# Will this change to a Trainium2 kernel pass its check?

The kernel runs 3 model parts in a row (amd135, samvit, qwen05) on the 8 cores of one Trainium2 chip. It is written with Tile and Bass and kept as a source tree under src/, which a build step joins into one file. The check builds it, runs it in the instruction-level simulator with the race detector on, and compares the outputs with a reference. The source before the change passes.

## The change

~~~diff
--- a/src/amd135/attend.py
+++ b/src/amd135/attend.py
@@ -33,5 +33,5 @@
     softmax.mixed(k, 3 * r + 2, 2, 12 * r + 12)
     for g in range(GROUPS):
         for w in range(WINDOWS):
-            softmax.weights(k, 12 * r + 4 * g + w, columns.width(w))
+            softmax.weights(k, 12 * r + 4 * g + w, 128 - 32 * w, 32 if w == 1 else 0)
 
--- a/src/amd135/columns.py
+++ b/src/amd135/columns.py
@@ -2,7 +2,7 @@
 from src.common import softmax
 from src.common.pe import add
 HALVES = (slice(0, 64), slice(64, 128))
-PARTS = {0: [(0, 128)], 1: [(32, 64), (64, 128)], 2: [(64, 128)], 3: [(96, 128)]}
+FIRST = (0, 0, 64, 96)
 def scores(k, r, g, w):
     t, s, pe = k.t, k.s, k.pe
     m, n = 12 * r + 4 * g + w, 128 - 32 * w
@@ -27,7 +27,8 @@
     last.then_inc(s.st, 1)
 def values(k, r, g, w):
     t, s, pe = k.t, k.s, k.pe
-    m, n = 12 * r + 4 * g + w, 128 - 32 * w
+    m, lo = 12 * r + 4 * g + w, FIRST[w]
+    n = 128 - lo
     pe.wait_ge(s.ex, m + 1)
     if w == 0:
         pe.wait_ge(s.va, r + 1)
@@ -39,13 +40,9 @@
             hl = 2 * hd + a
             v0 = 65 * (4 * g + hl)
             for u in range(2):
-                for lo, hi in PARTS[w]:
-                    at = hd * 2 * n + u * n + lo - 32 * w
-                    lhsT = t.pT[:, m % 3, a, at : at + hi - lo]
-                    first = w == 0 and hl == 0 and u == 0
-                    out = t.bank(3)[lo:hi, 65 * hl : 65 * hl + 65]
-                    last = add(pe, out, lhsT, t.vg[:, 2 * w + u, v0 : v0 + 65], start=first, stop=w == 3 and hl == 3 and u == 1)
+                at = (2 * hd + u) * n
+                out = t.bank(3)[lo:128, 65 * hl : 65 * hl + 65]
+                first, end = w == 0 and hl == 0 and u == 0, w == 3 and hl == 3 and u == 1
+                last = add(pe, out, t.pT[:, m % 4, a, at : at + n], t.vg[:, 2 * w + u, v0 : v0 + 65], start=first, stop=end)
     last.then_inc(s.pvd, 1)
-def width(w):
-    return 4 * (128 - 32 * w)
 
--- a/src/common/arena.py
+++ b/src/common/arena.py
@@ -32,12 +32,12 @@
     ("mE", [2, 6], BF, None),
     ("mL", [6], BF, None),
     ("mT", [3, P], BF, None),
-    ("pT", [3, 2, 512], BF, None),
+    ("pT", [4, 2, 512], BF, None),
     ("rs4", [3, 4], F32, None),
     ("mix", [768], BF, None),
     ("mixT", [6, P], BF, None),
-    ("sg", [2, 512], BF, None),
-    ("hid", [2, 768], BF, None),
+    ("sg", [2, 512], BF, "@pT"),
+    ("hid", [2, 768], BF, "@pT+4096"),
     ("hidT", [24, P], BF, None),
     ("stat", [16], F32, None),
     ("lnst", [16], F32, None),
@@ -78,13 +78,14 @@
     ("yb", [7, 16], BF, "@pT+3904"),
     ("yo", [896], BF, "@pT+4160"),
     ("tabA", [384], F32, "@hidT"),
-    ("tabT", [640], F32, "@ra"),
     ("tabB", [512], F32, "@hidT+1536"),
     ("tq", [1], F32, "@hidT+3584"),
     ("vrow", [P], BF, "@hidT+3648"),
     ("cs2", [2, 32], BF, "@hidT+3904"),
     ("knock", [16], BF, "@hidT+4096"),
     ("knocks", [8, 16], BF, "@hidT+4160"),
+    ("tabT", [640], F32, "@ring+110592"),
+    ("vrow2", [P], BF, "@ring+113152"),
 ]
 BANKS = 8
 class Arena:
--- a/src/common/consts.py
+++ b/src/common/consts.py
@@ -2,11 +2,9 @@
 from concourse import bass
 from src.common.kinds import ALU, BF, CORES, F32, NEG, P
 VECS = [
-    ("amd135_g_a", 0, 0, 6), ("amd135_g_m", 0, 6, 6), ("amd135_g_a", 1, 12, 6), ("amd135_g_m", 1, 18, 6),
-    ("samvit_g_a", None, 24, 6), ("samvit_b_a", None, 30, 6), ("samvit_g_m", None, 36, 6), ("samvit_b_m", None, 42, 6),
-    ("samvit_b_q", None, 48, 6), ("samvit_b_k", None, 54, 6),
-    ("qwen05_g_a", None, 60, 7), ("qwen05_g_m", None, 67, 7), ("qwen05_b_q", None, 74, 7),
-    ("qwen05_b_k", None, 81, 1), ("qwen05_b_v", None, 82, 1),
+    ("samvit_g_a", 24, 6), ("samvit_b_a", 30, 6), ("samvit_g_m", 36, 6), ("samvit_b_m", 42, 6), ("samvit_b_q", 48, 6),
+    ("samvit_b_k", 54, 6), ("qwen05_g_a", 60, 7), ("qwen05_g_m", 67, 7), ("qwen05_b_q", 74, 7), ("qwen05_b_k", 81, 1),
+    ("qwen05_b_v", 82, 1),
 ]
 COS, NVEC = 83, 85
 BROWS = [("samvit_b_v", 0, 1), ("samvit_b_o", 1, 1), ("samvit_b_up", 2, 4), ("samvit_b_down", 6, 1)]
@@ -28,53 +26,66 @@
     return a, b, c, d
 def load(k):
     nc, t, ins = k.nc, k.t, k.ins
-    a, b, c, d = tables(nc)
-    me = nc.sync.partition_id()
+    a, b, c, k.tab_turn = tables(nc)
     x = ins["amd135_x"][:, :].rearrange("(j r i) f -> r j i f", r=CORES, i=16)
-    nc.sync.dma_start(t.xb[:], x[me])
-    me2 = nc.scalar.partition_id()
+    nc.sync.dma_start(t.xb[:], x[nc.sync.partition_id()])
     nc.scalar.dma_start(t.tabA[:], a[:, :])
+    for i, name in enumerate(("amd135_g_a", "amd135_g_m")):
+        nc.scalar.dma_start(t.vrow[12 * i : 12 * i + 12, :], ins[name][:, :].rearrange("l (n p) -> (l n) p", p=P))
+    me = nc.scalar.partition_id()
     for j, name in enumerate(("amd135_cos", "amd135_sin")):
         turn = ins[name][:, :].rearrange("(j r i) f -> r j i f", r=CORES, i=16)
-        nc.scalar.dma_start(t.cs2[:, j], turn[me2])
-    for name, layer, col, n in VECS:
-        src = ins[name][:] if layer is None else ins[name][layer]
-        nc.gpsimd.dma_start(t.vrow[col : col + n, :], src.rearrange("(n p) -> n p", p=P))
-    for i, name in enumerate(("qwen05_cos", "qwen05_sin")):
-        src = bass.AP(tensor=ins[name][:, :].tensor, offset=0, ap=[[32, 1], [0, 4], [1, 32]])
-        nc.gpsimd.dma_start(t.vrow[COS + i : COS + i + 1, :].rearrange("p (n e) -> p n e", n=4), src)
-    nc.scalar.dma_start(t.tabT[:], d[:, :])
+        nc.scalar.dma_start(t.cs2[:, j], turn[me])
+    nc.scalar.dma_start(t.tq[:], c[me])
     nc.scalar.dma_start(t.tabB[:], b[:, :].broadcast_to([P, 512]))
-    nc.scalar.dma_start(t.tq[:], c[me2])
-    nc.gpsimd.memset(t.brow[:], 0.0)
-    for name, row, n in BROWS:
-        nc.gpsimd.dma_start(t.brow[row : row + n, :], ins[name][:].rearrange("(n f) -> n f", f=768))
-    parity = nc.sync.partition_id() % 2
-    bias = ins["samvit_pos_bias"][:, :]
-    for a_half in range(2):
-        src = bass.AP(tensor=bias.tensor, offset=2047 * a_half + 896 - 128 * parity, ap=[[1, P], [4094, 6], [1, 256]])
-        nc.sync.dma_start(t.hank[:, a_half], src)
 def build(k):
     nc, t = k.nc, k.t
     v = nc.vector
+    v.tensor_copy(t.eye[:], t.tabA[:].rearrange("p (n f) -> p n f", n=3))
+    nc.tensor.transpose(t.bank16(7)[:, 0:24], t.vrow[0:24, :], t.eye[0:24, 0, 0:24])
     v.tensor_copy(t.x[:], t.xb[:])
-    v.tensor_copy(t.eye[:], t.tabA[:].rearrange("p (n f) -> p n f", n=3))
+    v.tensor_copy(t.vecs[:, 0:24], t.bank16(7)[:, 0:24])
     v.tensor_copy(t.cs[:, 0:2], t.cs2[:])
     v.tensor_scalar(t.cs[:, 2:4], t.cs2[:], 0.125, None, ALU.mult)
     v.tensor_scalar(t.mask[:], t.tabB[:].rearrange("p (r i) -> p r i", r=8), t.tq[:], NEG, ALU.is_gt, ALU.mult)
     v.tensor_copy(t.maskw[:].rearrange("p u (r i) -> p u r i", r=8), t.mask[:, :, 0:32].rearrange("p r (u i) -> p u r i", u=2))
+    nc.gpsimd.memset(t.stat[:, 15:16], -0.5)
+    nc.gpsimd.memset(t.vA[:], 1.0)
+    nc.gpsimd.memset(t.mT[:], 0.0)
+    nc.gpsimd.memset(t.pT[:, 1], 0.0)
+    nc.gpsimd.memset(t.ones[:], 1.0)
+    nc.gpsimd.memset(t.ones32[:], 1.0)
+    nc.gpsimd.memset(t.brow[:], 0.0)
+def load_later(k):
+    t, s, ins, sp = k.t, k.s, k.ins, k.sp
+    for name, col, n in VECS:
+        sp.dma_start(t.vrow2[col - 24 : col - 24 + n, :], ins[name][:].rearrange("(n p) -> n p", p=P)).then_inc(s.lc, 16)
+    for i, name in enumerate(("qwen05_cos", "qwen05_sin")):
+        src = bass.AP(tensor=ins[name][:, :].tensor, offset=0, ap=[[32, 1], [0, 4], [1, 32]])
+        dst = t.vrow2[COS - 24 + i : COS - 23 + i, :].rearrange("p (n e) -> p n e", n=4)
+        sp.dma_start(dst, src).then_inc(s.lc, 16)
+    sp.dma_start(t.tabT[:], k.tab_turn[:, :]).then_inc(s.lc, 16)
+    for name, row, n in BROWS:
+        sp.dma_start(t.brow[row : row + n, :], ins[name][:].rearrange("(n f) -> n f", f=768)).then_inc(s.lb, 16)
+    parity = sp.partition_id() % 2
+    bias = ins["samvit_pos_bias"][:, :]
+    for a in range(2):
+        src = bass.AP(tensor=bias.tensor, offset=2047 * a + 896 - 128 * parity, ap=[[1, P], [4094, 6], [1, 256]])
+        sp.dma_start(t.hank[:, a], src).then_inc(s.lb, 16)
+def build_later(k):
+    t, s, v = k.t, k.s, k.dve
+    k.pe.wait_ge(s.lc, 16 * (len(VECS) + 3))
+    columns = t.bank16(7)[:, 0 : NVEC - 24]
+    k.pe.wait_ge(s.qt, 1)
+    k.pe.transpose(columns, t.vrow2[0 : NVEC - 24, :], t.eye[0 : NVEC - 24, 0, 0 : NVEC - 24]).then_inc(s.lv2, 1)
+    v.wait_ge(s.lv2, 1)
+    v.tensor_copy(t.vecs[:, 24:NVEC], columns).then_inc(s.lv2, 1)
     v.tensor_copy(t.turn[:], t.tabT[:].rearrange("p (n f) -> p n f", n=5))
     own = t.eye[:, 1, 0:2].unsqueeze(1).broadcast_to([P, 7, 2])
     v.tensor_scalar(t.mnew[:].rearrange("p (g b) -> p g b", b=2), own, -NEG, NEG, ALU.mult, ALU.add)
-    nc.gpsimd.memset(t.ones[:], 1.0)
-    nc.gpsimd.memset(t.ones32[:], 1.0)
-    nc.gpsimd.memset(t.vA[:], 1.0)
-    nc.gpsimd.memset(t.mT[:], 0.0)
-    nc.gpsimd.memset(t.stat[:, 15:16], -0.5)
-    columns = t.bank16(7)[:, 0:NVEC]
-    nc.tensor.transpose(columns, t.vrow[0:NVEC, :], t.eye[0:NVEC, 0, 0:NVEC])
-    v.tensor_copy(t.vecs[:, 0:NVEC], columns)
-    v.tensor_scalar(t.vecs[:, 48:54], t.vecs[:, 48:54], 0.125, None, ALU.mult)
+    v.wait_ge(s.lv2, 2)
+    v.tensor_scalar(t.vecs[:, 48:54], t.vecs[:, 48:54], 0.125, None, ALU.mult).then_inc(s.lv2, 1)
+    k.pe.wait_ge(s.lv2, 2)
 def gain(k, col):
     return lambda c0, c1: k.t.vecs[:, col + c0 : col + c1].unsqueeze(2).broadcast_to([P, c1 - c0, P])
 
--- a/src/common/signals.py
+++ b/src/common/signals.py
@@ -6,6 +6,7 @@
 gu sg hid th hT2 dn
 xa lxa y0a ly0 y1a ly1
 pk lpk pv lpv bn
+lc lb lv2
 kn ck cka ckv hq lhq
 qp qa qd qg pga pgb lpg y2a ly2
 ea ev ep eg es
--- a/src/common/softmax.py
+++ b/src/common/softmax.py
@@ -1,6 +1,7 @@
 from src.common.kinds import ACT, ALU, P, X
 from src.common.pe import add
 RING = 3
+KEPT = 4
 def open_unit(k, n):
     if n >= RING:
         k.pe.wait_ge(k.s.mxf, n - RING + 1)
@@ -13,13 +14,14 @@
     half = slice(64 * a, 64 * a + 64)
     one = k.t.eye[half, 1, r : r + 1].broadcast_to([64, P])
     add(k.pe, out.rearrange("p (u n) -> p u n", u=copies), one, mT[half].unsqueeze(1).broadcast_to([64, copies, n]))
-def weights(k, m, width):
+def weights(k, m, n, at=0):
     t, s = k.t, k.s
     k.act.wait_ge(s.st, m + 1)
-    if m >= RING:
-        k.act.wait_ge(s.pvd, m - RING + 1)
-    src = t.pair(2 + m % 2)[:].rearrange("p (a n) -> p a n", a=2)[:, :, 0:width]
-    k.act.activation(t.pT[:, m % RING, :, 0:width], src, ACT.Exp).then_inc(s.ex, 1)
+    if m >= KEPT:
+        k.act.wait_ge(s.pvd, m - KEPT + 1)
+    src = t.pair(2 + m % 2)[:].rearrange("p (a n) -> p a n", a=2)[:, :, 0 : 4 * n].rearrange("p a (h n) -> p a h n", n=n)
+    out = t.pT[:, m % KEPT, :, 0 : 4 * (n + at)].rearrange("p a (h n) -> p a h n", n=n + at)[:, :, :, at:]
+    k.act.activation(out, src, ACT.Exp).then_inc(s.ex, 1)
 def open_columns(k, m):
     if m >= 2:
         k.pe.wait_ge(k.s.ex, m - 1)
--- a/src/common/stream.py
+++ b/src/common/stream.py
@@ -1,4 +1,7 @@
 from src.common.arena import RING
+def fill_all(k, first, loads, used):
+    for i, pieces in enumerate(loads):
+        fill(k, first + i, pieces, used[i])
 def fill(k, n, pieces, used):
     assert len(pieces) == 2
     if used is not None:
--- a/src/samvit/attend.py
+++ b/src/samvit/attend.py
@@ -65,7 +65,7 @@
             hl = 2 * hd + a
             v0 = 65 * (4 * g + hl)
             for u in range(2):
-                lhsT = t.pT[:, m % 3, a, 256 * hd + 128 * u :][:, 0:128]
+                lhsT = t.pT[:, m % 4, a, 256 * hd + 128 * u :][:, 0:128]
                 out_ = t.bank(3)[:, 65 * hl : 65 * hl + 65]
                 last = add(pe, out_, lhsT, t.vp[:, u, v0 : v0 + 65], start=hl == 0 and u == 0, stop=hl == 3 and u == 1)
     last.then_inc(s.pvd, 1)
@@ -88,5 +88,5 @@
     out.turned(k, ROUND, 0)
     softmax.mixed(k, 3 * ROUND + 2, 2, FIRST_COLUMNS + 3)
     for g in range(3):
-        softmax.weights(k, FIRST_COLUMNS + g, 512)
+        softmax.weights(k, FIRST_COLUMNS + g, 128)
 
--- a/src/schedule.py
+++ b/src/schedule.py
@@ -22,7 +22,7 @@
 from src.samvit import qkv as sam_qkv
 from src.samvit import swap
 AMD135 = """ring kg vg kt eye mask maskw vecs cs csr x xb hT ra rb kr qr kT vA qT mE mL mT pT rs4 mix mixT sg hid hidT stat
-xs"""
+xs brow hank turn mnew tabT vrow2"""
 SAMVIT = "ring eye vecs brow hank x xb hT kT vA qT mE mT pT rs4 mix mixT hid hidT stat lnst xs kp vp kn kpos xq"
 QWEN05 = """ring eye vecs turn ones ones32 mnew stat kpos xq pgh pgx yq qx qa qs qm qh qk qc qg qn vt ma mb mc nm d28 qw qwn rq qo
 ph px sq hq yp ys yb yo"""
@@ -32,22 +32,40 @@
     with k.tc.collective(replica_groups=[list(range(CORES))], shared_outs=[t.knocks[:]], sems=1) as cc:
         inc = cc.remote_dma_broadcast_einops(t.knocks[:], t.knock[:], remote_sem=cc.sems[0], repeat="R p f -> S p R f")
         cc.wait_inc(cc.sems[0], inc, acquire=[t.knocks[:]], block_collective=True)
+def feed(k):
+    s = k.s
+    used = [None] * RING + plan.used(s, 0) + plan.used(s, 1)
+    for r in range(LAYERS):
+        n, loads = LOADS * r, list(plan.loads(k, r))
+        stream.fill_all(k, n, loads[0:3], used[n:])
+        if r == 0:
+            consts.load_later(k)
+        k.sp.wait_ge((s.vr0, s.vr1)[r], 16)
+        stream.fill_all(k, n + 3, loads[3:], used[n + 3 :])
+    n = sam_config.FIRST_LOAD
+    stream.fill_all(k, n, list(sam_plan.loads(k))[0:3], used[n:])
+def feed_more(k):
+    s = k.s
+    used, n = plan.used(s, 1)[2:] + sam_plan.used(s), sam_config.FIRST_LOAD + 3
+    loads = list(sam_plan.loads(k))[3:]
+    k.sp.wait_ge(s.xa, 16)
+    stream.fill_all(k, n, loads[0:3], used)
+    k.sp.wait_ge(s.pv, 16)
+    stream.fill_all(k, n + 3, loads[3:], used[3:])
+    cache.load(k)
+    stream.fill_all(k, q_config.FIRST_LOAD, q_plan.loads(k), used[6:])
 def amd135(k):
     s = k.s
     tensors = k.used(AMD135) + [k.y0_all[:, :, :]]
     with k.tc.tile_critical(done=k.ended(tensors, (s.ep, s.ea, s.ev, s.eg, s.es))):
-        used = [None] * RING
+        feed(k)
         for r in range(LAYERS):
-            for i, pieces in enumerate(plan.loads(k, r)):
-                stream.fill(k, LOADS * r + i, pieces, used[LOADS * r + i])
-            used += plan.used(s, r)
-        for i, pieces in enumerate(sam_plan.loads(k)):
-            stream.fill(k, sam_config.FIRST_LOAD + i, pieces, used[sam_config.FIRST_LOAD + i])
-        for r in range(LAYERS):
-            norm.rms(k, 2 * r, 2 * r, consts.gain(k, 12 * r), EPS)
+            norm.rms(k, 2 * r, 2 * r, consts.gain(k, 6 * r), EPS)
             qkv.products(k, r)
             qkv.turns(k, r)
             qkv.leave(k, r)
+            if r == 0:
+                consts.build_later(k)
             gather.keys_and_values(k, r)
             attend.emit(k, r)
             weight = lambda c, r=r: stream.row(k, *plan.narrow(r, plan.WO + c), 768)
@@ -57,7 +75,7 @@
             out.product(k, r, 1, weight)
             out.residual(k, r)
             gather.release(k, r)
-            norm.rms(k, 2 * r + 1, 2 * r + 1, consts.gain(k, 12 * r + 6), EPS)
+            norm.rms(k, 2 * r + 1, 2 * r + 1, consts.gain(k, 12 + 6 * r), EPS)
             mlp.emit(k, r)
             finish.residual(k, r, r == LAYERS - 1)
         finish.hand_over(k, 2 * LAYERS)
@@ -71,9 +89,7 @@
     s = k.s
     tensors = k.used(SAMVIT) + [k.y1_all[:, :, :]]
     with k.tc.tile_critical(done=k.ended(tensors, (s.ep, s.ea, s.ev, s.eg, s.es))):
-        cache.load(k)
-        for i, pieces in enumerate(q_plan.loads(k)):
-            stream.fill(k, q_config.FIRST_LOAD + i, pieces, ([(s.dn, 2)] + sam_plan.used(s))[i])
+        feed_more(k)
         sam_finish.begin(k)
         norm.layer(k, sam_config.NORM, 0, sam_config.X0, sam_config.G_A, sam_config.B_A, sam_config.EPS)
         sam_qkv.products(k)
@@ -126,8 +142,8 @@
     nc = k.nc
     k.y1_all = nc.dram_tensor("y1_all", [P, CORES, 768], BF)
     k.y0_all = nc.dram_tensor("y0_all", [P, CORES, 768], BF)
+    first_meeting(k)
     consts.load(k)
-    first_meeting(k)
     consts.build(k)
     amd135(k)
     out0 = k.outs[0][:, :].rearrange("(j r i) f -> j i r f", r=CORES, i=16)
~~~

## Review

The diff places tabT and the new tile vrow2 in the ring buffer at offsets 110592 and 113152, and aliases sg and hid over pT. The question is where src/common/arena.py places ring, pT and the tiles aliased on them, and how large each one is.

~~~text
$ cat -n src/common/arena.py | sed -n '1,80p'
1	from concourse import mybir
2	from src.common.kinds import BF, F32, P
3	BYTES = {BF: 2, F32: 4}
4	RING, SLOT = 10, 6144
5	ROWS = [
6	    ("ring", [RING, SLOT], BF, None),
7	    ("kg", [8, 768], BF, None),
8	    ("vg", [8, 780], BF, None),
9	    ("kt", [6, 1024], BF, None),
10	    ("eye", [3, P], BF, None),
11	    ("mask", [8, 64], BF, None),
12	    ("maskw", [2, P], BF, None),
13	    ("vecs", [96], F32, None),
14	    ("brow", [768], BF, None),
15	    ("cs", [4, 32], F32, None),
16	    ("csr", [4, 32], F32, None),
17	    ("hank", [2, 6, 256], BF, None),
18	    ("turn", [5, P], BF, None),
19	    ("ones", [P], BF, None),
20	    ("ones32", [P], F32, None),
21	    ("mnew", [14], BF, None),
22	    ("x", [768], F32, None),
23	    ("xb", [768], BF, None),
24	    ("hT", [6, P], BF, None),
25	    ("ra", [768], BF, None),
26	    ("rb", [768], BF, None),
27	    ("kr", [768], BF, None),
28	    ("qr", [768], BF, None),
29	    ("kT", [6, P], BF, None),
30	    ("vA", [12, 65], BF, None),
31	    ("qT", [6, P], BF, None),
32	    ("mE", [2, 6], BF, None),
33	    ("mL", [6], BF, None),
34	    ("mT", [3, P], BF, None),
35	    ("pT", [3, 2, 512], BF, None),
36	    ("rs4", [3, 4], F32, None),
37	    ("mix", [768], BF, None),
38	    ("mixT", [6, P], BF, None),
39	    ("sg", [2, 512], BF, None),
40	    ("hid", [2, 768], BF, None),
41	    ("hidT", [24, P], BF, None),
42	    ("stat", [16], F32, None),
43	    ("lnst", [16], F32, None),
44	    ("xs", [768], BF, "@qr"),
45	    ("kp", [2, 768], BF, "@kt"),
46	    ("vp", [2, 780], BF, "@kt+3072"),
47	    ("kn", [4, 1024], BF, "@kg"),
48	    ("kpos", [4, 8, P], BF, "@vg"),
49	    ("xq", [768], BF, "@kr"),
50	    ("pgh", [8, 14], BF, "@rb"),
51	    ("pgx", [8, 14], F32, "@rb+256"),
52	    ("yq", [8, 112], F32, "@kt"),
53	    ("qx", [7, 2], F32, "@pT"),
54	    ("qa", [7, 2], F32, "@pT+64"),
55	    ("qs", [7, 2], F32, "@pT+128"),
56	    ("qm", [8], F32, "@pT+192"),
57	    ("qh", [7, 2], BF, "@pT+256"),
58	    ("qk", [9, 2], BF, "@pT+320"),
59	    ("qc", [30], F32, "@pT+384"),
60	    ("qg", [14, 2], BF, "@pT+512"),
61	    ("qn", [2], BF, "@pT+576"),
62	    ("vt", [P], BF, "@pT+640"),
63	    ("ma", [28], F32, "@pT+896"),
64	    ("mb", [28], F32, "@pT+1024"),
65	    ("mc", [28], BF, "@pT+1152"),
66	    ("nm", [1], F32, "@pT+1216"),
67	    ("d28", [28], BF, "@pT+1280"),
68	    ("qw", [2, 224], BF, "@pT+1344"),
69	    ("qwn", [2, 14], BF, "@pT+2240"),
70	    ("rq", [28], F32, "@pT+2304"),
71	    ("qo", [7, 2], BF, "@pT+2432"),
72	    ("ph", [7, 2], BF, "@pT+2496"),
73	    ("px", [7, 2], F32, "@pT+2560"),
74	    ("sq", [80], BF, "@pT+2624"),
75	    ("hq", [80], BF, "@pT+2816"),
76	    ("yp", [112], F32, "@pT+3008"),
77	    ("ys", [112], F32, "@pT+3456"),
78	    ("yb", [7, 16], BF, "@pT+3904"),
79	    ("yo", [896], BF, "@pT+4160"),
80	    ("tabA", [384], F32, "@hidT"),
~~~

The lines show RING 10 and SLOT 6144 in two-byte elements, so a slot is 12288 bytes and 110592 = 9 * 12288 is the start of slot 9. With four rings pT is 4 * 2 * 512 * 2 = 8192 bytes; sg takes 0 to 2048 and hid 4096 to 7168 of it. Hazards: load 9 against tabT and vrow2, sg and hid against pT readers, stale pT zeros, queue blocking. The question, from stream.fill in the diff, is how a load picks its slot.

~~~text
$ cat -n src/common/stream.py | sed -n '1,50p'
1	from src.common.arena import RING
2	def fill(k, n, pieces, used):
3	    assert len(pieces) == 2
4	    if used is not None:
5	        k.sp.wait_ge(*used)
6	    for at, src in pieces:
7	        rows, width = src.shape[1], src.shape[2]
8	        dst = k.t.ring[: src.shape[0], n % RING, at : at + rows * width].rearrange("p (r w) -> p r w", r=rows)
9	        k.sp.dma_start(dst, src).then_inc(k.s.ld[n % RING], 16)
10	def chunks(matrix, first, count):
11	    return matrix.rearrange("(c p) w -> p c w", p=128)[:, first : first + count]
12	def row(k, n, at, width):
13	    return k.t.ring[:, n % RING, at : at + width]
~~~

The arena put tabT at the start of slot 9 and vrow2 inside slot 9. The diff's feed uses LOADS, FIRST_LOAD and plan.used. The question is where these constants and functions are defined and what values LOADS and FIRST_LOAD hold.

~~~text
$ grep -rnE 'LOADS|FIRST_LOAD|def (used|loads)|FIRST_COLUMNS|ROUND =|\.(ex|qt|vr0|vr1|pvd|lb|hid|lv2)\b' src
src/qwen05/mix.py:4:from src.qwen05.config import FIRST_LOAD
src/qwen05/mix.py:8:    n = FIRST_LOAD + 6
src/qwen05/config.py:3:FIRST_LOAD = 27
src/qwen05/mlp.py:4:from src.qwen05.config import BLOCKS, CHUNKS, FIRST_LOAD
src/qwen05/mlp.py:8:    for n in (FIRST_LOAD + 4, FIRST_LOAD + 5):
src/qwen05/plan.py:2:from src.qwen05.config import FIRST_LOAD
src/qwen05/plan.py:5:        return (FIRST_LOAD, 896 * c) if c < 5 else (FIRST_LOAD + 1, 896 * (c - 5))
src/qwen05/plan.py:7:        return (FIRST_LOAD + 1, 1792 + 896 * c) if c < 4 else (FIRST_LOAD + 2, 896 * (c - 4))
src/qwen05/plan.py:9:    return FIRST_LOAD + load, first + width * c
src/qwen05/plan.py:11:    return FIRST_LOAD + 6, 1024 * bk + 64 * j
src/qwen05/plan.py:12:def loads(k):
src/qwen05/qkv.py:3:from src.qwen05.config import B_QKV, CHUNKS, COS, FIRST_LOAD, HIGH, HIGH_TURNED, LOW, LOW_TURNED, SIN, TURNED
src/qwen05/qkv.py:7:    for n in range(FIRST_LOAD, FIRST_LOAD + 4):
src/samvit/config.py:2:ROUND = 2
src/samvit/config.py:3:LOADS, FIRST_LOAD = 9, 18
src/samvit/config.py:6:FIRST_COLUMNS = 24
src/samvit/mlp.py:21:        pe.wait_ge(s.hid, HID0 + j - 1)
src/samvit/mlp.py:33:    k.pe.wait_ge(s.hid, HID0 + j + 1)
src/samvit/mlp.py:36:    flips(k.pe, t.bank16(6 + j % 2), t.hid[:, j % 2], 0, 6, t.eye[:, 0]).then_inc(s.th, 1)
src/samvit/mlp.py:55:        a.activation(t.hid[:, j % 2], t.pair(j % 2)[:, 0:768], ACT.Gelu_apprx_tanh).then_inc(s.hid, 1)
src/samvit/plan.py:2:from src.samvit.config import FIRST_LOAD
src/samvit/plan.py:5:    return FIRST_LOAD + c // 8, 768 * (c % 8)
src/samvit/plan.py:7:    return FIRST_LOAD + 3 + c // 2, 3072 * (c % 2) + 768 * j
src/samvit/plan.py:9:    return FIRST_LOAD + 6 + c // 8, 768 * (c % 8)
src/samvit/plan.py:10:def loads(k):
src/samvit/plan.py:20:def used(s):
src/samvit/attend.py:3:from src.samvit.config import AT, FIRST_COLUMNS, FIRST_UNIT, ORDER, ROUND
src/samvit/attend.py:37:    m = FIRST_COLUMNS + g
src/samvit/attend.py:57:    m = FIRST_COLUMNS + g
src/samvit/attend.py:58:    pe.wait_ge(s.ex, m + 1)
src/samvit/attend.py:71:    last.then_inc(s.pvd, 1)
src/samvit/attend.py:74:    k.pe.wait_ge(s.qt, ROUND + 1)
src/samvit/attend.py:87:        softmax.mixed(k, 3 * ROUND + g, g, FIRST_COLUMNS + g + 1)
src/samvit/attend.py:89:    softmax.mixed(k, 3 * ROUND + 2, 2, FIRST_COLUMNS + 3)
src/samvit/attend.py:91:        softmax.weights(k, FIRST_COLUMNS + g, 512)
src/samvit/qkv.py:41:    k.dve.scalar_tensor_tensor(t.qT[:], rows(2), 0.125, over(B_Q8), ALU.mult, ALU.add).then_inc(s.qt, 1)
src/schedule.py:3:from src.amd135.config import EPS, LAYERS, LOADS
src/schedule.py:42:                stream.fill(k, LOADS * r + i, pieces, used[LOADS * r + i])
src/schedule.py:45:            stream.fill(k, sam_config.FIRST_LOAD + i, pieces, used[sam_config.FIRST_LOAD + i])
src/schedule.py:76:            stream.fill(k, q_config.FIRST_LOAD + i, pieces, ([(s.dn, 2)] + sam_plan.used(s))[i])
(65 lines in all)
~~~

fill writes slot n % 10 after its used wait; samvit has FIRST_LOAD 18 and qwen05 27. In the diff's feed the first ten used entries are None, so load 9 enters slot 9 with no wait of its own, over tabT and vrow2. The question, from k.sp.wait_ge on vr0 in feed, is where gather increments vr0 and which engine work precedes it.

~~~text
$ cat -n src/common/gather.py | sed -n '1,80p'
cat: src/common/gather.py: No such file or directory
~~~

The question, from the gather call and the wait in feed, is which lines name vr0, vr1, and which import gather, LOADS and LAYERS in src/amd135.

~~~text
$ grep -rnE 'vr0|vr1|LAYERS|LOADS|\blv2\b|s\.(vs|va|qt|tv|tk|cs|lk|lv|ks|kv|vl)\b|import.*gather|def ended|s\.pt\b|s\.lb|s\.lc' src/amd135
src/amd135/config.py:1:LAYERS = 2
src/amd135/config.py:2:LOADS = 9
src/amd135/plan.py:1:from src.amd135.config import LOADS
src/amd135/plan.py:5:    return LOADS * r + c // 8, 768 * (c % 8)
src/amd135/plan.py:7:    return LOADS * r + base + c // 3, 2048 * (c % 3)
src/amd135/plan.py:9:    return LOADS * r + 7 + c // 8, 768 * (c % 8)
src/amd135/columns.py:33:        pe.wait_ge(s.va, r + 1)
src/amd135/columns.py:34:        pe.wait_ge((s.vr0, s.vr1)[r], 16)
src/amd135/finish.py:1:from src.amd135.config import LAYERS
src/amd135/finish.py:11:    exchange.wait_credits(k, s.crd, LAYERS)
src/amd135/attend.py:10:    k.pe.wait_ge(s.qt, r + 1)
src/amd135/attend.py:12:    k.pe.wait_ge(s.va, r + 1)
src/amd135/qkv.py:25:    flips(k.pe, t.bank16(6 + which), src, 0, 6, t.eye[:, 0]).then_inc(s.tk, 1)
src/amd135/qkv.py:29:    v.tensor_scalar(t.csr[:], t.cs[:], t.stat[:, 1:2], None, ALU.mult).then_inc(s.cs, 1)
src/amd135/qkv.py:33:            v.wait_ge(s.cs, r + 1)
src/amd135/qkv.py:49:        a.wait_ge(s.lv, 16 * r)
src/amd135/qkv.py:51:    a.activation(t.vA[:, :, 0:64], src, ACT.Copy, scale=t.stat[:, 1:2]).then_inc(s.va, 1)
src/amd135/qkv.py:52:    a.wait_ge(s.tk, 2 * r + 1)
src/amd135/qkv.py:54:        a.wait_ge(s.lk, 16 * r)
src/amd135/qkv.py:56:    a.wait_ge(s.tk, 2 * r + 2)
src/amd135/qkv.py:57:    a.copy(t.qT[:].rearrange("p c n -> p (c n)"), t.bank16(7)[:, 0:768]).then_inc(s.qt, 1)
src/amd135/gather.py:8:    exchange.gather(k, t.kg, t.kT[:].rearrange("p c n -> p (c n)"), (s.ka0, s.ka1)[r], s.lk)
src/amd135/gather.py:9:    k.pool.wait_ge(s.va, r + 1)
src/amd135/gather.py:10:    exchange.gather_rows(k, t.vg, t.vA[:].rearrange("p h e -> p (h e)"), (s.vr0, s.vr1)[r], s.lv)
~~~

The path src/common/gather.py does not exist; the other result shows LOADS 9, LAYERS 2, and src/amd135/gather.py 9-10 passing vg and vA to gather_rows with vr0 after pool waits s.va. Line 51 of qkv.py increments va, and line 57 increments qt later on act. The question is what the whole of gather.py makes the pool engine wait for.

~~~text
$ cat -n src/amd135/gather.py | sed -n '1,30p'
1	from src.amd135.config import PAIRS
2	from src.common import exchange
3	def keys_and_values(k, r):
4	    t, s = k.t, k.s
5	    k.pool.wait_ge(s.kt, r + 1)
6	    if r:
7	        exchange.wait_credits(k, s.crd, r)
8	    exchange.gather(k, t.kg, t.kT[:].rearrange("p c n -> p (c n)"), (s.ka0, s.ka1)[r], s.lk)
9	    k.pool.wait_ge(s.va, r + 1)
10	    exchange.gather_rows(k, t.vg, t.vA[:].rearrange("p h e -> p (h e)"), (s.vr0, s.vr1)[r], s.lv)
11	    in_order(k, r)
12	def in_order(k, r):
13	    t, s = k.t, k.s
14	    k.pool.wait_ge((s.ka0, s.ka1)[r], exchange.ARRIVED)
15	    src = t.kg[:].rearrange("p r (h b i) -> p h b r i", h=PAIRS, b=8)
16	    for hp in range(PAIRS):
17	        out = t.kt[:, hp].rearrange("p (b r i) -> p b r i", b=8, r=8)
18	        k.pool.tensor_copy(out, src[:, hp]).then_inc(s.kl, 1)
19	def release(k, r):
20	    s = k.s
21	    k.pool.wait_ge(s.pvd, 12 * r + 12)
22	    exchange.give_credits(k, s.crd, s.crl)
~~~

In gather.py vr0 comes from exchange.gather_rows. The question, from WO and plan.used in the diff, is what pieces load 9 writes and whether plan.used(s, 0) covers slot 9.

~~~text
$ cat -n src/amd135/plan.py | sed -n '1,50p'
1	from src.amd135.config import LOADS
2	from src.common.stream import chunks
3	WK, WV, WQ, WO = 0, 6, 12, 18
4	def narrow(r, c):
5	    return LOADS * r + c // 8, 768 * (c % 8)
6	def hidden(r, base, c):
7	    return LOADS * r + base + c // 3, 2048 * (c % 3)
8	def down(r, c):
9	    return LOADS * r + 7 + c // 8, 768 * (c % 8)
10	def loads(k, r):
11	    w = {n: k.ins["amd135_w_" + n][r] for n in ("q", "k", "v", "o", "gate", "up", "down")}
12	    yield (0, chunks(w["k"], 0, 6)), (6 * 768, chunks(w["v"], 0, 2))
13	    yield (0, chunks(w["v"], 2, 4)), (4 * 768, chunks(w["q"], 0, 4))
14	    yield (0, chunks(w["q"], 4, 2)), (2 * 768, chunks(w["o"], 0, 6))
15	    for name in ("gate", "up"):
16	        for c in (0, 3):
17	            yield (0, chunks(w[name], c, 2)), (2 * 2048, chunks(w[name], c + 2, 1))
18	    for c in (0, 8):
19	        yield (0, chunks(w["down"], c, 4)), (4 * 768, chunks(w["down"], c + 4, 4))
20	def used(s, r):
21	    return [(s.qkv, 3 * r + 2), (s.qkv, 3 * r + 3), (s.o, r + 1)] + [(s.gu, 8 * r + 8)] * 4 + [(s.dn, r + 1)] * 2
~~~

src/amd135/gather.py lines 8 and 10 name exchange.gather and exchange.gather_rows. The question is where these are defined, which engine triggers them and what the definitions wait for.

~~~text
$ grep -rnE 'def |wait_ge|remote_dma|trigger|prep|barrier|inc' src/common/exchange.py
3:def gather(k, dst, src, arrived, left):
4:    k.pool.remote_dma_broadcast_einops(dst[:], src, remote_sem=arrived, local_sem=left, repeat="R p f -> S p R f")
5:def gather_rows(k, dst, src, arrived, left):
6:    k.pool.remote_dma_broadcast_einops(dst[:], src, remote_sem=arrived, local_sem=left, repeat="R (b i) f -> S (R i) b f", sizes={"i": 16})
7:def scatter_rows(k, dst, src, arrived, left):
8:    k.pool.remote_dma_broadcast_einops(dst, src, remote_sem=arrived, local_sem=left, rearrange="R (S i) f -> S (R i) f", sizes={"i": 16})
9:def give_credits(k, credit, left):
11:def wait_credits(k, credit, rounds):
12:    k.pool.wait_ge(credit, ARRIVED * rounds)
~~~

qkv.py lines 49 to 57 showed the order va, then tk, then qt on act. The question is what stands before build_later's wait for qt in the kernel's qkv stage, and who writes kT and qT.

~~~text
$ cat -n src/amd135/qkv.py | sed -n '1,60p'
1	from src.amd135.plan import WK, WQ, WV, narrow
2	from src.common.kinds import ACT, ALU, P
3	from src.common.pe import flips, wide
4	from src.common.stream import row
5	def products(k, r):
6	    t, s, pe = k.t, k.s, k.pe
7	    ready = -1
8	    for i, first in enumerate((WK, WV, WQ)):
9	        for c in range(6):
10	            if i == 0 and c in (0, 3):
11	                pe.wait_ge(s.ht, 4 * r + (1 if c == 0 else 2))
12	            n, at = narrow(r, first + c)
13	            if n > ready:
14	                pe.wait_ge(s.ld[n % 10], 32 * (n // 10 + 1))
15	                ready = n
16	            last = wide(pe, t.pair(i), t.hT[:, c], row(k, n, at, 768), c == 0, c == 5)
17	        last.then_inc(s.qkv, 1)
18	        if i == 1:
19	            keys_side(k, r, 0)
20	    keys_side(k, r, 1)
21	def keys_side(k, r, which):
22	    t, s = k.t, k.s
23	    k.pe.wait_ge(s.kr, 2 * r + which + 1)
24	    src = (t.kr, t.qr)[which]
25	    flips(k.pe, t.bank16(6 + which), src, 0, 6, t.eye[:, 0]).then_inc(s.tk, 1)
26	def turns(k, r):
27	    t, s, v = k.t, k.s, k.dve
28	    v.wait_ge(s.rs, 2 * r + 1)
29	    v.tensor_scalar(t.csr[:], t.cs[:], t.stat[:, 1:2], None, ALU.mult).then_inc(s.cs, 1)
30	    for which, (bank, out) in enumerate(((0, t.kr), (2, t.qr))):
31	        v.wait_ge(s.qkv, 3 * r + (1, 3)[which])
32	        if which == 0:
33	            v.wait_ge(s.cs, r + 1)
34	        src = t.pair(bank)[:, 0:768].rearrange("p (h t e) -> p h t e", t=2, e=32)
35	        cos = t.csr[:, 2 * which].unsqueeze(1)
36	        sin = t.csr[:, 2 * which + 1].unsqueeze(1).broadcast_to([P, 12, 32])
37	        b = t.rb[:].rearrange("p (h t e) -> p h t e", t=2, e=32)
38	        a = t.ra[:].rearrange("p (h t e) -> p h t e", t=2, e=32)
39	        v.tensor_tensor(a, src, cos.unsqueeze(1).broadcast_to([P, 12, 2, 32]), ALU.mult)
40	        v.scalar_tensor_tensor(b[:, :, 0], src[:, :, 1], -1.0, sin, ALU.mult, ALU.mult)
41	        v.tensor_tensor(b[:, :, 1], src[:, :, 0], sin, ALU.mult).then_inc(s.rp, 1)
42	        v.wait_ge(s.rp, 2 * r + which + 1)
43	        v.tensor_tensor(out[:], t.ra[:], t.rb[:], ALU.add).then_inc(s.kr, 1)
44	def leave(k, r):
45	    t, s, a = k.t, k.s, k.act
46	    a.wait_ge(s.qkv, 3 * r + 2)
47	    a.wait_ge(s.rs, 2 * r + 1)
48	    if r:
49	        a.wait_ge(s.lv, 16 * r)
50	    src = t.pair(1)[:, 0:768].rearrange("p (h e) -> p h e", e=64)
51	    a.activation(t.vA[:, :, 0:64], src, ACT.Copy, scale=t.stat[:, 1:2]).then_inc(s.va, 1)
52	    a.wait_ge(s.tk, 2 * r + 1)
53	    if r:
54	        a.wait_ge(s.lk, 16 * r)
55	    a.copy(t.kT[:].rearrange("p c n -> p (c n)"), t.bank16(6)[:, 0:768]).then_inc(s.kt, 1)
56	    a.wait_ge(s.tk, 2 * r + 2)
57	    a.copy(t.qT[:].rearrange("p c n -> p (c n)"), t.bank16(7)[:, 0:768]).then_inc(s.qt, 1)
~~~

gather.py makes pool wait kt and va before the vg broadcast. Neither follows the transpose or turn copy of build_later, which come after qt and lv2. plan.py line 12 makes load 9 write its slot from offset 0, over tabT and vrow2. The question is where ended, given to tile_critical in the diff, is defined.

~~~text
$ grep -rnE 'def ended|\.(lb|lc|es|ep|lv2)\b|\.sems|s\.es|done=|def used|semaphore|ended' src
src/samvit/plan.py:20:def used(s):
src/schedule.py:33:        inc = cc.remote_dma_broadcast_einops(t.knocks[:], t.knock[:], remote_sem=cc.sems[0], repeat="R p f -> S p R f")
src/schedule.py:34:        cc.wait_inc(cc.sems[0], inc, acquire=[t.knocks[:]], block_collective=True)
src/schedule.py:38:    with k.tc.tile_critical(done=k.ended(tensors, (s.ep, s.ea, s.ev, s.eg, s.es))):
src/schedule.py:73:    with k.tc.tile_critical(done=k.ended(tensors, (s.ep, s.ea, s.ev, s.eg, s.es))):
src/schedule.py:101:    with k.tc.tile_critical(done=k.ended(tensors, (s.ep, s.ea, s.ev, s.eg, s.es))):
src/common/ctx.py:10:    def used(self, names):
src/common/ctx.py:12:    def ended(self, tensors, engines):
src/common/ctx.py:18:        for eng, sem in ((self.pe, s.ep), (self.act, s.ea), (self.dve, s.ev), (self.pool, s.eg), (self.sp, s.es)):
src/common/signals.py:16:            setattr(self, name, tc.alloc_semaphore(name))
src/common/signals.py:17:        self.ld = [tc.alloc_semaphore(f"ld{i}") for i in range(slots)]
src/amd135/plan.py:20:def used(s, r):
~~~

The question is which library or docs lines describe how the race detector decides that two accesses are ordered.

~~~text
$ grep -rnE '[Rr]ace.?[Dd]etect|vector clock|happens.before|data race' docs
(library or docs, not printed)
~~~

The grep over src/ points to src/common/ctx.py lines 12 and 18 for ended, with sp ending on s.es. The question is whether ended makes sp wait for the unwaited lb transfers or only signals the end of each engine's program.

~~~text
$ cat -n src/common/ctx.py | sed -n '1,45p'
1	from src.common.arena import RING, Arena
2	from src.common.signals import Signals
3	class Ctx:
4	    def __init__(self, tc, ins, outs):
5	        nc = tc.nc
6	        self.tc, self.nc, self.ins, self.outs = tc, nc, ins, outs
7	        self.pe, self.act, self.dve, self.pool, self.sp = nc.tensor, nc.scalar, nc.vector, nc.gpsimd, nc.sync
8	        self.t = Arena(nc)
9	        self.s = Signals(tc, RING)
10	    def used(self, names):
11	        return [getattr(self.t, n)[:] for n in names.split()] + [p[:] for p in self.t.pairs]
12	    def ended(self, tensors, engines):
13	        return {(sem, 1): tensors for sem in engines}
14	    def close(self, pe, act, dve):
15	        s = self.s
16	        for eng, last in ((self.pe, pe), (self.act, act), (self.dve, dve)):
17	            eng.wait_ge(*last)
18	        for eng, sem in ((self.pe, s.ep), (self.act, s.ea), (self.dve, s.ev), (self.pool, s.eg), (self.sp, s.es)):
19	            eng.sem_inc(sem, 1)
~~~

ctx.py lines 12 to 19 show no wait on lb or lc: close waits on pe, act and dve, then each engine, sp included, increments its end semaphore. The remaining question is what the check says of load 9 against the reads of tabT and vrow2.

## Verdict

1. tabT moves to ring + 110592, and the new tile vrow2 stands at ring + 113152. arena.py line 4 gives slots of 6144 * 2 = 12288 bytes, and 9 * 12288 = 110592, so both lie in slot 9.
2. stream.py lines 4-9: load n fills slot n % 10 after its used wait. LOADS is 9, so load 9 is the first load of layer 1 and enters slot 9; the first ten used entries are None. plan.py line 12 writes it from offset 0.
3. Before, the tables were outside the ring and Tile ordered their readers. Now sp waits for vr0 before load 3, and loads 3 to 9 have no wait of their own.
4. gather.py lines 5-10: vr0 follows kt and va. qkv.py lines 51-57 place both before qt, for which the transpose of vrow2 waits; the DVE copy of tabT follows lv2. No line read orders either before load 9. This risk weighs most and should fire.
5. The diff adds no wait on lb, and ctx.py lines 14-19 add none, so brow and hank likely race with their samvit readers too.
6. sg takes 0-2048 and hid 4096-7168 of pT; the zeroed slot 1, 2048-4096, stays clear. Ordering of mlp writes after the last values is likely but open.
7. Deadlock: load_later waits for nothing on pe, and samvit's first three used entries are (dn, 1), (qkv, 5), (qkv, 6), so no cycle was found; the rest is open.

Forecast: data race.

## The check

~~~text
tile_stack_amd135_samvit_qwen05.py: 42 modules, 1543 lines
E   concourse.bass_interp.WorkerRaceCondition: Worker process crashed during simulation: 1 (exit code 1), 2 (exit code 1), 3 (exit code 1), 4 (exit code 1), 5 (exit code 1), 6 (exit code 1), 7 (exit code 1), 8 (exit code 1)
E   Worker 1 raised bass_rust.RaceCondition: Single-core race (core 0)
E   WRITE(timed_kernel/ring_94) without proper synchronization with prior op READ(timed_kernel/tabT_175) which is DVE instruction #21, but this WRITE is only synchronized with DVE instructions through #15. The current op is SDMA packets on HWDGE queue of SP (qSPDynamicHW) engines 0,1,2,3,4,5,6,7,8,9,10,11,12,13,14,15 (#39 on engine 0).
E   Prior Instruction I-390 : DVE TensorCopy out=[dt.bfloat16@timed_kernel/turn_106_set:[[640, 128], [1, 640]]] in=[dt.float32@timed_kernel/tabT_175_set:[[640, 128], [1, 640]]]  layer=timed_kernel
E   Current Instruction I-253 :  SP DMACopy out=[dt.bfloat16@timed_kernel/ring_94_set+55296:[[61440, 128], [768, 6], [1, 768]]] in=[dt.bfloat16@amd135_w_k_set+589824:[[768, 128], [98304, 6], [1, 768]]] queue=qSPDynamicHW mode=Copy oob_is_err=True cce_op=AluOpType.bypass single_packet=False ant_dge_precooked=True  update:S[ld9]+=16 layer=timed_kernel
E   Prior READ AP: PhysicalAccessPattern(ap=[[640, 128], [1, 640]], offset=0, dtype=dt.float32, dynamic_ap_info=None, memref='timed_kernel/tabT_175', memsetref='timed_kernel/tabT_175_set', shape_register=None, bass_ap=None)
E   Current WRITE AP: PhysicalAccessPattern(ap=[[61440, 128], [768, 6], [1, 768]], offset=55296, dtype=dt.bfloat16, dynamic_ap_info=None, memref='timed_kernel/ring_94', memsetref='timed_kernel/ring_94_set', shape_register=None, bass_ap=None)
E   Shadow view of prior READ:108
E   Shadow view of current WRITE:744
E   Prior Instruction Traceback:
E     File "test_sim_stack_amd135_samvit_qwen05.py", line 1161, in test_tile_stack_amd135_samvit_qwen05
E       _rtest()
E     File "test_sim_stack_amd135_samvit_qwen05.py", line 867, in test_tile_stack_amd135_samvit_qwen05
E       _ret = tile_stack_amd135_samvit_qwen05_kernel(tc, ins, outs)
E     File "src/main.py:13, in tile_stack_amd135_samvit_qwen05_kernel
E       schedule__run(common_ctx__Ctx(tc, ins, outs))
E     File "src/schedule.py:148, in schedule__run
E       schedule__amd135(k)
E     File "src/schedule.py:68, in schedule__amd135
E       common_consts__build_later(k)
E     File "src/common/consts.py:83, in common_consts__build_later
E       v.tensor_copy(t.turn[:], t.tabT[:].rearrange("p (n f) -> p n f", n=5))
E   Current Instruction Traceback:
E     File "test_sim_stack_amd135_samvit_qwen05.py", line 1161, in test_tile_stack_amd135_samvit_qwen05
E       _rtest()
E     File "test_sim_stack_amd135_samvit_qwen05.py", line 867, in test_tile_stack_amd135_samvit_qwen05
E       _ret = tile_stack_amd135_samvit_qwen05_kernel(tc, ins, outs)
E     File "src/main.py:13, in tile_stack_amd135_samvit_qwen05_kernel
E       schedule__run(common_ctx__Ctx(tc, ins, outs))
E     File "src/schedule.py:148, in schedule__run
E       schedule__amd135(k)
E     File "src/schedule.py:61, in schedule__amd135
E       schedule__feed(k)
E     File "src/schedule.py:40, in schedule__feed
E       common_stream__fill_all(k, n, loads[0:3], used[n:])
E     File "src/common/stream.py:4, in common_stream__fill_all
E       common_stream__fill(k, first + i, pieces, used[i])
E     File "src/common/stream.py:12, in common_stream__fill
E       k.sp.dma_start(dst, src).then_inc(k.s.ld[n % common_arena__RING], 16)
E   caused by RuntimeError: in instruction I-253: OpDebugInfo(OpDebugInfoData { op_name: None, tensorizer_id: None, filename: Some("tile_stack_amd135_samvit_qwen05.py"), lineno: Some(505), bass_funcname: Some("common_stream__fill"), kernel_name: Some("test_tile_stack_amd135_samvit_qwen05:timed_kernel"), 
E   (The other workers' errors are in this exception's `raised`, and on stderr.)
1 failed
~~~

## Finding the cause

The check reported the write of load 9 (I-253, ld9) against the DVE read of tabT (I-390, consts.py line 83). The question, on the changed source, is which lines name lv2, lc and lb, so that a wait for load 9 gets the right count and the lb waiters are known.

~~~text
$ grep -rnE '\b(lv2|lc|lb)\b|used = |brow|hank' src
src/samvit/mlp.py:24:    wide(pe, t.pair(j % 2), bias(k, B_UP + j), t.brow, True, False)
src/samvit/mlp.py:40:        wide(pe, t.pair(2), bias(k, B_DOWN), t.brow, True, False)
src/samvit/attend.py:14:        add(k.pe, banks[a], t.eye[:, 2], t.hank[:, a, 2 * g : 2 * g + 2], stop=True).then_inc(s.mx, 1)
src/samvit/attend.py:52:                key_bias = t.hank[:, a, 2 * g + hd, 128 * u : 128 * u + 128]
src/samvit/qkv.py:14:    wide(pe, t.pair(1), bias(k, B_V), t.brow, True, False)
src/schedule.py:25:xs brow hank turn mnew tabT vrow2"""
src/schedule.py:26:SAMVIT = "ring eye vecs brow hank x xb hT kT vA qT mE mT pT rs4 mix mixT hid hidT stat lnst xs kp vp kn kpos xq"
src/schedule.py:37:    used = [None] * RING + plan.used(s, 0) + plan.used(s, 1)
src/schedule.py:101:        out.product(k, sam_config.ROUND, 0, weight, (sam_qkv.bias(k, sam_config.B_O), k.t.brow))
src/common/arena.py:14:    ("brow", [768], BF, None),
src/common/arena.py:17:    ("hank", [2, 6, 256], BF, None),
src/common/signals.py:9:lc lb lv2
src/common/consts.py:58:    nc.gpsimd.memset(t.brow[:], 0.0)
src/common/consts.py:62:        sp.dma_start(t.vrow2[col - 24 : col - 24 + n, :], ins[name][:].rearrange("(n p) -> n p", p=P)).then_inc(s.lc, 16)
src/common/consts.py:66:        sp.dma_start(dst, src).then_inc(s.lc, 16)
src/common/consts.py:67:    sp.dma_start(t.tabT[:], k.tab_turn[:, :]).then_inc(s.lc, 16)
src/common/consts.py:69:        sp.dma_start(t.brow[row : row + n, :], ins[name][:].rearrange("(n f) -> n f", f=768)).then_inc(s.lb, 16)
src/common/consts.py:74:        sp.dma_start(t.hank[:, a], src).then_inc(s.lb, 16)
src/common/consts.py:77:    k.pe.wait_ge(s.lc, 16 * (len(VECS) + 3))
src/common/consts.py:80:    k.pe.transpose(columns, t.vrow2[0 : NVEC - 24, :], t.eye[0 : NVEC - 24, 0, 0 : NVEC - 24]).then_inc(s.lv2, 1)
src/common/consts.py:81:    v.wait_ge(s.lv2, 1)
src/common/consts.py:82:    v.tensor_copy(t.vecs[:, 24:NVEC], columns).then_inc(s.lv2, 1)
src/common/consts.py:86:    v.wait_ge(s.lv2, 2)
src/common/consts.py:87:    v.tensor_scalar(t.vecs[:, 48:54], t.vecs[:, 48:54], 0.125, None, ALU.mult).then_inc(s.lv2, 1)
src/common/consts.py:88:    k.pe.wait_ge(s.lv2, 2)
~~~

The grep shows lv2 incremented by the transpose (consts.py line 80), the vecs copy (line 82) and the scaling (line 87), and no wait on lb. lc is waited for on pe at line 77. The grep also shows used at schedule.py line 37. The question for this run is whether a wait of sp on lv2 before load 9 orders it after the reads of tabT and vrow2.

The race detector names the sp transfer I-253 (ld9, from amd135_w_k of layer 1) writing ring over tabT, which DVE I-390 (turn copy, consts.py line 83) reads. The change placed tabT and vrow2 at ring + 110592 and + 113152, inside slot 9 (110592 = 9 * 12288). Load 9 is the first user of slot 9, but schedule.py line 37 gives it None as its used entry, and the sp wait on vr0 follows va and kt, not build_later. On DVE the turn copy comes after the vecs copy (second lv2 increment) and before the scaling (third increment), so lv2 at 3 stands after the read of tabT, and also after the transpose of vrow2, which gave the first.

~~~diff
--- a/src/schedule.py
+++ b/src/schedule.py
@@ -34,7 +34,7 @@
         cc.wait_inc(cc.sems[0], inc, acquire=[t.knocks[:]], block_collective=True)
 def feed(k):
     s = k.s
-    used = [None] * RING + plan.used(s, 0) + plan.used(s, 1)
+    used = [None] * (RING - 1) + [(s.lv2, 3)] + plan.used(s, 0) + plan.used(s, 1)
     for r in range(LAYERS):
         n, loads = LOADS * r, list(plan.loads(k, r))
         stream.fill_all(k, n, loads[0:3], used[n:])
~~~

The race on tabT and vrow2 should be gone and load 9 should wait without a cycle, since build_later needs transfers that sp issues earlier. The check likely passes; the remaining doubt is brow and hank, whose lb increments no wait reads and which the sp queue order may cover.

~~~text
tile_stack_amd135_samvit_qwen05.py: 42 modules, 1543 lines
E   concourse.bass_interp.WorkerRaceCondition: Worker process crashed during simulation: 2 (exit code 1), 3 (exit code 1), 4 (exit code 1), 5 (exit code 1), 7 (exit code 1), 8 (exit code 1)
E   Worker 2 raised bass_rust.SemaphoreRace: Pool (I-5822) clears semaphore 153:lb from 96 to 0 but is not ordered after these increments of it, which may then land after it:
E     SP (I-232) (incremented it to 16)
E     SP (I-233) (incremented it to 32)
E     SP (I-234) (incremented it to 48)
E     SP (I-235) (incremented it to 64)
E     SP (I-238) (incremented it to 80)
E     SP (I-239) (incremented it to 96)
E   (The other workers' errors are in this exception's `raised`, and on stderr.)
1 failed
~~~

The race on tabT is no longer the error; the run now stops where Pool clears lb at 96 without being ordered after its six sp increments. The earlier grep shows brow read at samvit/qkv.py line 14. The question is where the first pe use of brow stands there, and what waits precede it.

~~~text
$ cat -n src/samvit/qkv.py | sed -n '1,42p'
1	from src.common.kinds import ACT, ALU, P
2	from src.common.pe import wide
3	from src.common.stream import row
4	from src.samvit.config import B_K, B_Q8, B_V, NORM
5	from src.samvit.plan import WK, WQ, WV, narrow
6	def arrive(k, c):
7	    n, _ = narrow(c)
8	    k.pe.wait_ge(k.s.ld[n % 10], 32 * (n // 10 + 1))
9	def products(k):
10	    t, s, pe = k.t, k.s, k.pe
11	    pe.wait_ge(s.ht, 2 * NORM + 2)
12	    arrive(k, WK)
13	    turned(k, 0, WK).then_inc(s.qkv, 1)
14	    wide(pe, t.pair(1), bias(k, B_V), t.brow, True, False)
15	    for c in range(6):
16	        if c == 2:
17	            arrive(k, WV + c)
18	        last = wide(pe, t.pair(1), t.hT[:, c], row(k, *narrow(WV + c), 768), False, c == 5)
19	    last.then_inc(s.qkv, 1)
20	    arrive(k, WQ + 4)
21	    turned(k, 2, WQ).then_inc(s.qkv, 1)
22	def bias(k, r):
23	    return k.t.eye[:, 0, r : r + 1].broadcast_to([P, P])
24	def turned(k, pair, first):
25	    t = k.t
26	    for hp in range(6):
27	        out = t.pair(pair)[:, 128 * hp : 128 * hp + 128]
28	        for c in range(6):
29	            n, at = narrow(first + c)
30	            last = k.pe.matmul(out, row(k, n, at + 128 * hp, 128), t.hT[:, c], start=c == 0, stop=c == 5)
31	    return last
32	def leave(k):
33	    t, s = k.t, k.s
34	    over = lambda col: t.vecs[:, col : col + 6].unsqueeze(2).broadcast_to([P, 6, P])
35	    rows = lambda pair: t.pair(pair)[:, 0:768].rearrange("p (c n) -> p c n", c=6)
36	    k.dve.wait_ge(s.qkv, 7)
37	    k.dve.tensor_tensor(t.kT[:], rows(0), over(B_K), ALU.add).then_inc(s.kt, 1)
38	    k.act.wait_ge(s.qkv, 8)
39	    k.act.copy(t.vA[:, :, 0:64], t.pair(1)[:, 0:768].rearrange("p (h e) -> p h e", e=64)).then_inc(s.va, 1)
40	    k.dve.wait_ge(s.qkv, 9)
41	    k.dve.scalar_tensor_tensor(t.qT[:], rows(2), 0.125, over(B_Q8), ALU.mult, ALU.add).then_inc(s.qt, 1)
~~~

The same grep shows hank read at samvit/attend.py lines 14 and 52. The question is which engine executes the line 52 read.

~~~text
$ cat -n src/samvit/attend.py | sed -n '1,80p'
1	from src.common import out, softmax
2	from src.common.pe import add
3	from src.samvit.config import AT, FIRST_COLUMNS, FIRST_UNIT, ORDER, ROUND
4	HALVES = (slice(0, 64), slice(64, 128))
5	def early(k, g):
6	    t, s = k.t, k.s
7	    n = FIRST_UNIT + AT["E", g]
8	    banks = [softmax.open_unit(k, n + a) for a in range(2)]
9	    keys = t.kp[:].rearrange("p u (h i) -> p h u i", h=6)
10	    for hd in range(2):
11	        for a, h in enumerate(HALVES):
12	            add(k.pe, banks[a][:, 256 * hd : 256 * hd + 256], t.qT[h, 2 * g + hd], keys[h, 2 * g + hd], start=hd == 0)
13	    for a in range(2):
14	        add(k.pe, banks[a], t.eye[:, 2], t.hank[:, a, 2 * g : 2 * g + 2], stop=True).then_inc(s.mx, 1)
15	def flip(k, g):
16	    t, s = k.t, k.s
17	    n = FIRST_UNIT + AT["T", g]
18	    k.pe.wait_ge(s.mxf, FIRST_UNIT + AT["E", g] + 2)
19	    bank = softmax.open_unit(k, n)
20	    for a in range(2):
21	        last = add(k.pe, bank[64 * a : 64 * a + 2, 0:128], t.mE[:, a, 2 * g : 2 * g + 2], t.eye[:, 0], start=True, stop=True)
22	    last.then_inc(s.mx, 1)
23	def maxima(k, kind, g):
24	    t, s = k.t, k.s
25	    n = FIRST_UNIT + AT[kind, g]
26	    if kind == "E":
27	        for a in range(2):
28	            softmax.row_maxima(k, n + a, t.mE[:, a, 2 * g : 2 * g + 2], per=2)
29	        return
30	    k.dve.wait_ge(s.mx, n + 1)
31	    for a in range(2):
32	        rows = slice(64 * a, 64 * a + 2)
33	        last = k.dve.tensor_copy(t.mT[rows, g, :], t.bank(n % softmax.RING)[rows, 0:128])
34	    last.then_inc(s.mxf, 1)
35	def scores(k, g):
36	    t, s, pe = k.t, k.s, k.pe
37	    m = FIRST_COLUMNS + g
38	    pe.wait_ge(s.mxf, FIRST_UNIT + AT["T", g] + 1)
39	    pair = softmax.open_columns(k, m)
40	    for hd in range(2):
41	        hp, base = 2 * g + hd, 256 * hd
42	        for u in range(2):
43	            for a, h in enumerate(HALVES):
44	                out_ = pair[:, 512 * a + base + 128 * u :][:, 0:128]
45	                add(pe, out_, t.kp[h, u, 128 * hp : 128 * hp + 128], t.qT[h, hp], start=hd == 0 and u == 0)
46	        for a in range(2):
47	            softmax.add_maxima(k, pair[:, 512 * a + base :][:, 0:256], a, hd, t.mT[:, g], 128, 2)
48	    for hd in range(2):
49	        for u in range(2):
50	            for a in range(2):
51	                out_ = pair[:, 512 * a + 256 * hd + 128 * u :][:, 0:128]
52	                key_bias = t.hank[:, a, 2 * g + hd, 128 * u : 128 * u + 128]
53	                last = add(pe, out_, key_bias, t.eye[:, 2], stop=hd == 1 and u == 1)
54	    last.then_inc(s.st, 1)
55	def values(k, g):
56	    t, s, pe = k.t, k.s, k.pe
57	    m = FIRST_COLUMNS + g
58	    pe.wait_ge(s.ex, m + 1)
59	    pe.wait_ge(s.mi, 3 * ROUND + g)
60	    if g == 0:
61	        pe.wait_ge(s.va, ROUND + 1)
62	        pe.wait_ge(s.pv, 16)
63	    for hd in range(2):
64	        for a in range(2):
65	            hl = 2 * hd + a
66	            v0 = 65 * (4 * g + hl)
67	            for u in range(2):
68	                lhsT = t.pT[:, m % 4, a, 256 * hd + 128 * u :][:, 0:128]
69	                out_ = t.bank(3)[:, 65 * hl : 65 * hl + 65]
70	                last = add(pe, out_, lhsT, t.vp[:, u, v0 : v0 + 65], start=hl == 0 and u == 0, stop=hl == 3 and u == 1)
71	    last.then_inc(s.pvd, 1)
72	def emit(k):
73	    s = k.s
74	    k.pe.wait_ge(s.qt, ROUND + 1)
75	    k.pe.wait_ge(s.pk, 16)
76	    k.pe.wait_ge(s.va, ROUND + 1)
77	    for f, g in (
78	        (early, 0), (early, 1), (flip, 0), (early, 2), (scores, 0), (flip, 1), (scores, 1), (flip, 2), (values, 0),
79	        (scores, 2), (values, 1), (values, 2),
80	    ):
~~~

The lb increments come from sp in load_later (consts.py lines 69 and 74). The question, from feed_more in the diff, is in which order the samvit region issues its stages, so that one pe wait stands before each use of brow and hank.

~~~text
$ cat -n src/schedule.py | sed -n '34,113p'
34	        cc.wait_inc(cc.sems[0], inc, acquire=[t.knocks[:]], block_collective=True)
35	def feed(k):
36	    s = k.s
37	    used = [None] * (RING - 1) + [(s.lv2, 3)] + plan.used(s, 0) + plan.used(s, 1)
38	    for r in range(LAYERS):
39	        n, loads = LOADS * r, list(plan.loads(k, r))
40	        stream.fill_all(k, n, loads[0:3], used[n:])
41	        if r == 0:
42	            consts.load_later(k)
43	        k.sp.wait_ge((s.vr0, s.vr1)[r], 16)
44	        stream.fill_all(k, n + 3, loads[3:], used[n + 3 :])
45	    n = sam_config.FIRST_LOAD
46	    stream.fill_all(k, n, list(sam_plan.loads(k))[0:3], used[n:])
47	def feed_more(k):
48	    s = k.s
49	    used, n = plan.used(s, 1)[2:] + sam_plan.used(s), sam_config.FIRST_LOAD + 3
50	    loads = list(sam_plan.loads(k))[3:]
51	    k.sp.wait_ge(s.xa, 16)
52	    stream.fill_all(k, n, loads[0:3], used)
53	    k.sp.wait_ge(s.pv, 16)
54	    stream.fill_all(k, n + 3, loads[3:], used[3:])
55	    cache.load(k)
56	    stream.fill_all(k, q_config.FIRST_LOAD, q_plan.loads(k), used[6:])
57	def amd135(k):
58	    s = k.s
59	    tensors = k.used(AMD135) + [k.y0_all[:, :, :]]
60	    with k.tc.tile_critical(done=k.ended(tensors, (s.ep, s.ea, s.ev, s.eg, s.es))):
61	        feed(k)
62	        for r in range(LAYERS):
63	            norm.rms(k, 2 * r, 2 * r, consts.gain(k, 6 * r), EPS)
64	            qkv.products(k, r)
65	            qkv.turns(k, r)
66	            qkv.leave(k, r)
67	            if r == 0:
68	                consts.build_later(k)
69	            gather.keys_and_values(k, r)
70	            attend.emit(k, r)
71	            weight = lambda c, r=r: stream.row(k, *plan.narrow(r, plan.WO + c), 768)
72	            out.product(k, r, 0, weight)
73	            out.turn(k, r, 1)
74	            out.turned(k, r, 1)
75	            out.product(k, r, 1, weight)
76	            out.residual(k, r)
77	            gather.release(k, r)
78	            norm.rms(k, 2 * r + 1, 2 * r + 1, consts.gain(k, 12 + 6 * r), EPS)
79	            mlp.emit(k, r)
80	            finish.residual(k, r, r == LAYERS - 1)
81	        finish.hand_over(k, 2 * LAYERS)
82	        k.sp.wait_ge(s.y0a, 32)
83	        for sem in (s.lk, s.lv, s.crl):
84	            k.pool.wait_ge(sem, 16 * LAYERS)
85	        k.pool.wait_ge(s.lxa, 16)
86	        k.pool.wait_ge(s.ly0, 4)
87	        k.close((s.dn, LAYERS), (s.hT2, 8), (s.x, 4))
88	def samvit(k):
89	    s = k.s
90	    tensors = k.used(SAMVIT) + [k.y1_all[:, :, :]]
91	    with k.tc.tile_critical(done=k.ended(tensors, (s.ep, s.ea, s.ev, s.eg, s.es))):
92	        feed_more(k)
93	        sam_finish.begin(k)
94	        norm.layer(k, sam_config.NORM, 0, sam_config.X0, sam_config.G_A, sam_config.B_A, sam_config.EPS)
95	        sam_qkv.products(k)
96	        sam_qkv.leave(k)
97	        swap.keys_and_values(k)
98	        cache.turn(k)
99	        sam_attend.emit(k)
100	        weight = lambda i: stream.row(k, *sam_plan.narrow(sam_plan.WO + i), 768)
101	        out.product(k, sam_config.ROUND, 0, weight, (sam_qkv.bias(k, sam_config.B_O), k.t.brow))
102	        out.turn(k, sam_config.ROUND, 1)
103	        out.turned(k, sam_config.ROUND, 1)
104	        out.product(k, sam_config.ROUND, 1, weight)
105	        out.residual(k, sam_config.ROUND)
106	        norm.layer(k, sam_config.NORM + 1, 1, sam_config.X0 + 1, sam_config.G_M, sam_config.B_M, sam_config.EPS)
107	        sam_mlp.emit(k)
108	        sam_finish.end(k)
109	        sam_finish.hand_over(k)
110	        k.sp.wait_ge(s.y1a, 32)
111	        for sem, n in ((s.lpk, 16), (s.lpv, 16), (s.ly1, 4)):
112	            k.pool.wait_ge(sem, n)
113	        k.close((s.dn, 3), (s.hid, 12), (s.x, 7))
~~~

The printed lines show brow used at samvit/qkv.py line 14, samvit/mlp.py lines 24 and 40 and schedule.py line 101, and hank in pe products at samvit/attend.py lines 14 and 53; the grep found no wait on lb. schedule.py line 82 makes sp wait for y0a before k.close increments es, on which tile_critical's done map lists the region's tensors. The question for this run is whether a wait on lb at that place orders both the readers and the clear.

The detector names Pool I-5822 clearing lb from 96 to 0, unordered with the six sp increments of it. The change's load_later adds them: four BROWS transfers (consts.py line 69) and two hank transfers (line 74), 6 * 16 = 96, with no wait on lb in src/ by the earlier grep. Before the change, consts.load issued these transfers outside the critical region. Now the end semaphore es of sp is incremented by k.close once sp has passed line 82 of schedule.py, whose wait on y0a does not order the six lb increments.

~~~diff
--- a/src/schedule.py
+++ b/src/schedule.py
@@ -80,6 +80,7 @@
             finish.residual(k, r, r == LAYERS - 1)
         finish.hand_over(k, 2 * LAYERS)
         k.sp.wait_ge(s.y0a, 32)
+        k.sp.wait_ge(s.lb, 96)
         for sem in (s.lk, s.lv, s.crl):
             k.pool.wait_ge(sem, 16 * LAYERS)
         k.pool.wait_ge(s.lxa, 16)
~~~

The clear of lb should now be ordered after its six increments through es, and brow and hank should be complete before samvit reads them. No cycle is expected, since the six transfers are issued early on sp. The check likely passes.

~~~text
tile_stack_amd135_samvit_qwen05.py: 42 modules, 1544 lines
Relative error of output 0 in the simulator: 5.999e-03
Relative error of output 1 in the simulator: 7.619e-03
Relative error of output 2 in the simulator: 8.393e-03
1 passed
~~~

The fix was run again with one part left out at a time (lines of the changed kernel):
- src/schedule.py:37: needed; without it: E   concourse.bass_interp.WorkerRaceCondition: Worker process crashed during simulation: 1 (exit code 1), 2 (exit code 1), 3 (exit code 1), 4 (exit code 1), 5 (exit code 1), 6 (exit code 1), 7 (exit c
- src/schedule.py:83: needed; without it: E   concourse.bass_interp.WorkerRaceCondition: Worker process crashed during simulation: 2 (exit code 1), 4 (exit code 1), 5 (exit code 1), 6 (exit code 1)

## Why

The change places tabT and vrow2 in ring slot 9, whose first load, load 9, had None as its used entry (schedule.py line 37). The earlier sp wait for vr0 does not follow build_later, and the write raced with the DVE read of tabT (consts.py line 83). With (s.lv2, 3) as the entry, the run stopped on a SemaphoreRace instead.

The first try slipped in leaving lb without a wait: Pool's clear of lb was unordered with six sp increments. With sp waiting for lb at 96 the run passed. The runs do not isolate whether the read of vrow2 also raced.

In these runs, a None entry for load 9 failed with tabT inside slot 9 and held with tabT outside the ring; (s.lv2, 3) with the lb wait held with tabT inside.

Read before the verdict: src/common/arena.py:1-80, src/common/stream.py:1-50, src/common/gather.py:1-80, src/amd135/gather.py:1-30, src/amd135/plan.py:1-50, src/amd135/qkv.py:1-60, src/common/ctx.py:1-45.
